# Will this change to a Trainium2 kernel pass its check?

The kernel runs 3 model parts in a row (aimv2, helium, llama1b) on the 8 cores of one Trainium2 chip. It is written with Tile and Bass and kept as a source tree under src/, which a build step joins into one file. The check builds it, runs it in the instruction-level simulator with the race detector on, and compares the outputs with a reference. The source before the change passes.

## The change

~~~diff
--- a/src/common/arena.py
+++ b/src/common/arena.py
@@ -20,12 +20,12 @@
     rows=(0, 1, 2, 3), q=4, k=5, v=6, table=7,
     scores=(0, 1, 2, 3), weights=(4, 7), mix=(5, 6), project=(7, 1, 2, 3),
     gate=(4, 4, 6, 4), up=(5, 5, 7, 5), hidden=(0, 1), down=((6, 7), (2, 3), (2, 3), (2, 3)),
-    fold=(2, 6, 2, 0), out=(2, 3, 0, 3),
+    fold=(2, 6, 2, 0), out=(2, 3, 3, 3),
 )
 HELIUM = SimpleNamespace(
     norm=(1, 0), raw=(6, 6, 4), swapped=(7, 7, 5), scores=((6, 7), (6, 7), (4, 5)), weights=(0, 1), project=(2, 6, 7),
 )
-LLAMA1B = SimpleNamespace(chain=3, qkv=2, past=2, values=2, keys=(2, 3, 4, 5))
+LLAMA1B = SimpleNamespace(chain=3, qkv=2, past=2, values=2, keys=(6, 7, 4, 5))
 class Arena:
     def __init__(self, nc, stack):
         self.nc = nc
--- a/src/helium/attention.py
+++ b/src/helium/attention.py
@@ -3,7 +3,7 @@
 from src.common.types import P
 from src.helium.config import HEADS
 def slot(t, h):
-    return (t * HEADS + h) % 3
+    return (t * HEADS + h) % 4
 def scores(k, b, t, h):
     nc, number, i, keys = k.nc, HELIUM.scores[t][h], t * HEADS + h, (t + 1) * P
     bank = k.bank[number]
--- a/src/helium/loads.py
+++ b/src/helium/loads.py
@@ -13,8 +13,7 @@
     k.stream.load("load_angles", loads)
 def load_front(k, b, after):
     low, high = rows(k, b, 0), rows(k, b, 1)
-    k.stream.load("load_helium", low[:1] + high, after=after)
-    k.stream.load("load_helium_kv", low[1:], queue="scalar", after=after)
+    k.stream.load("load_helium", [low[0], low[1], high[0], low[2], high[1], high[2]], after=after)
 def load_back(k, b, after):
     src = k.ins["helium_w_o"][:, :].rearrange("(k p) c -> p k c", p=P)
     k.stream.load("load_helium_o", pieces(b.wo, b.wo[:], src, 8), after=after)
--- a/src/helium/plan.py
+++ b/src/helium/plan.py
@@ -29,6 +29,7 @@
     **per(TILES * HEADS, "rinv", [P, 1], F32),
 }
 SOFTMAX = {**per(3, "P", [P, TILES * P], BF16), **per(3, "PT", [P, TILES, P], BF16)}
+FOURTH = {"P3": ([P, TILES * P], BF16), "PT3": ([P, TILES, P], BF16)}
 SQUARES = per(2, "sq", [P, KT, P], BF16)
 ROTARY = {"turnA": ([P, 3, P], F32), "turnB": ([P, 3, P], F32)}
 KEYS = {"turnK": ([P, P], F32)}
@@ -43,6 +44,7 @@
         self.lay(WEIGHTS, arena.WEIGHTS2, arena.WEIGHTS2_END)
         self.work_end = self.lay({**WORK, **KEYS}, arena.WORK2, arena.WORK2_END)
         self.lay(ROTARY, self.lay(SOFTMAX, arena.SOFTMAX1, arena.HEADS1), arena.HEADS1)
+        self.lay(FOURTH, arena.WEIGHTS1 + 6 * arena.K, arena.WEIGHTS1 + 8 * arena.K)
         self.lay(SQUARES, arena.HEADS1, arena.HIDDEN1)
         self.receive_end = self.receive(RECEIVE, receive_at, arena.RECEIVE_END)
 
--- a/src/llama1b/plan.py
+++ b/src/llama1b/plan.py
@@ -4,8 +4,8 @@
 from src.llama1b.config import HEAD, HEADS, KT, OUT, PAIRS, PAST, QUARTERS, ROWS, SEQS, TILES
 CACHE = {
     **per(2, "kc", [P, SEQS // 2, TILES, HEAD], BF16),
+    "keysT": ([P, PAIRS, PAST], BF16),
     "vc": ([P, SEQS, TILES, HEAD], BF16),
-    "keysT": ([P, PAIRS, PAST], BF16),
 }
 FRONT_A = {"wq": ([P, KT, HEADS * HEAD], BF16)}
 FRONT_B = {"wkv": ([P, CORES, 2, 2, HEAD], BF16)}
--- a/src/schedule.py
+++ b/src/schedule.py
@@ -96,23 +96,21 @@
         (turn, a, 3), (rotate, b, 0), (own, a, b, 0), (warm, 4, 3),
         (scores, b, 0, 0), (scores, b, 0, 1), (fold, a, 2), (send_z, a, 2), (warm, 4, 3), (divide, b, 0, 0), (weights, b, 0, 0, dve), (warm, 4, 1),
         (divide, b, 0, 1), (weights, b, 0, 1, dve), (warm, 4, 1), *mix(0),
-        (down, a, 3, dve, act), (send_down, a, 3), (a_up.squares, a, 0, act), (up, a, 0, 0), (a_fold.rows, a, 1),
-        (sq, a, b, 1, dve), (products, a, b, 1, 0), (sums, b, 1), (roots, b, 1), (products, a, b, 1, 1), (rounded, b, 1), (values, b, 1),
-        (a_up.sums, a, 0), (a_up.roots, a, 0),
+        (down, a, 3, dve, act), (send_down, a, 3), (a_up.squares, a, 0, act), (up, a, 0, 0), keys[0], (a_up.sums, a, 0), (a_up.roots, a, 0),
+        (up, a, 0, 1), (a_up.activate, a, 0), keys[1], (a_fold.rows, a, 1), (turn, a, 0), (warm, 3, 1),
         (h_project.run, b, 0), (l_loads.load_front, c, [b.mixR[0]]), (l_loads.load_cache, c, "k", [1], [b.mixR[0]]),
-        (swap, b, 1), (l_enter.pick, b, c), (l_enter.send, c), (table, b, 1), (rotate, b, 1), (own, a, b, 1),
-        (scores, b, 1, 0), (scores, b, 1, 1), keys[0], (fold, a, 3), (send_z, a, 3), keys[1], (up, a, 0, 1), (a_fold.rows, a, 2),
-        (l_enter.gain, c), (l_loads.load_cache, c, "v", [0, 1], [c.xR]), (l_loads.load_back, c, [c.xR]),
-        (divide, b, 1, 0), (divide, b, 1, 1), (l_qkv.products, c, 0), (l_enter.sums, c), (l_enter.roots, c), (a_up.activate, a, 0),
-        (l_qkv.tables, c), (l_qkv.scale_tables, c), (l_qkv.products, c, 1),
-        (l_qkv.rotate, c), (weights, b, 1, 0, act), (weights, b, 1, 1, act), keys[2], keys[3],
-        (l_scores.spread, c), *mix(1), (turn, a, 0), (a_fold.rows, a, 3), (outputs.send_first, a, b), (l_scores.scores, c), (sq, a, b, 2, dve),
+        (sq, a, b, 1, dve), (l_enter.pick, b, c), (l_enter.send, c), (products, a, b, 1, 0), (sums, b, 1), (roots, b, 1), (products, a, b, 1, 1),
+        (rounded, b, 1), (values, b, 1), (fold, a, 3), (send_z, a, 3), (swap, b, 1), (table, b, 1), keys[2], (a_fold.rows, a, 2),
+        (l_enter.gain, c), (l_loads.load_cache, c, "v", [0, 1], [c.xR]), (l_loads.load_back, c, [c.xR]), (rotate, b, 1), (own, a, b, 1),
+        (l_qkv.products, c, 0), (l_enter.sums, c), (l_enter.roots, c), (l_qkv.tables, c), (l_qkv.scale_tables, c), (l_qkv.products, c, 1),
+        (l_qkv.rotate, c), keys[3], (scores, b, 1, 0), (scores, b, 1, 1),
+        (l_scores.spread, c), (a_fold.rows, a, 3), (outputs.send_first, a, b), (warm, 2, 2), (l_scores.scores, c), (sq, a, b, 2, dve),
         (l_scores.exponents, c), (products, a, b, 2, 0), (sums, b, 2), (roots, b, 2), (products, a, b, 2, 1), (l_scores.divide, c), (rounded, b, 2),
         (l_mix.turn, c), (table, b, 2), (swap, b, 2), (values, b, 2),
-        (l_mix.values, c), (rotate, b, 2), (own, a, b, 2), (warm, 6, 2), (l_mix.lift, c), (l_mix.send, c),
-        (scores, b, 2, 0), (scores, b, 2, 1), (down, a, 0, dve, act), (send_down, a, 0), (divide, b, 2, 0), (divide, b, 2, 1),
-        (weights, b, 2, 0, dve), (weights, b, 2, 1, act), *mix(2), (outputs.store_first, a, b), (l_project.run, b, c), (h_project.run, b, 1), (fold, a, 0),
-        (a_fold.rows, a, 0), (warm, 3, 2), (h_project.run, b, 2),
+        (l_mix.values, c), (rotate, b, 2), (own, a, b, 2), (divide, b, 1, 0), (divide, b, 1, 1), (warm, 6, 2), (l_mix.lift, c), (l_mix.send, c),
+        (scores, b, 2, 0), (scores, b, 2, 1), (weights, b, 1, 0, dve), (weights, b, 1, 1, act), *mix(1), (divide, b, 2, 0), (divide, b, 2, 1),
+        (down, a, 0, dve, act), (send_down, a, 0), (weights, b, 2, 0, dve), (weights, b, 2, 1, act), *mix(2), (outputs.store_first, a, b),
+        (l_project.run, b, c), (h_project.run, b, 1), (fold, a, 0), (a_fold.rows, a, 0), (warm, 3, 2), (h_project.run, b, 2),
         (outputs.send_last, a, b, c), (outputs.store_last, a, b, c),
     ]
 
~~~

## Review

The diff changes bank tables in src/common/arena.py, where llama1b keys move from banks 2 and 3 to 6 and 7. Which arena constants bound WEIGHTS1, SOFTMAX1 and HEADS1?

~~~text
$ cat -n src/common/arena.py | sed -n '1,80p'
1	from types import SimpleNamespace
2	from src.common.types import BF16, F32, P
3	SLAB = 207 * 1024
4	BANKS = 8
5	K = 1024
6	ENTRY, ENTRY_KEYS, ENTRY_END = 0, 16 * K, 24 * K
7	WEIGHTS1, WEIGHTS1_END = 24 * K, 49 * K
8	WORK1, WORK1_END = 49 * K, 88 * K
9	SOFTMAX1 = WORK1
10	HEADS1 = WORK1 + 8 * K
11	HIDDEN1, HIDDEN1_END = WORK1 + 12 * K, WORK1 + 12 * K + 7040
12	DOWN1 = WORK1_END - 11 * K
13	WEIGHTS2, WEIGHTS2_END = 88 * K, 112 * K
14	TWIN2, TWIN2_END = WEIGHTS2 + 8 * K, WEIGHTS2 + 16 * K
15	WORK2, WORK2_END = 112 * K, 132 * K
16	CONSTS, CONSTS_END = 132 * K, 136 * K
17	RECEIVE, RECEIVE_END = 136 * K, 206 * K
18	assert RECEIVE_END <= SLAB
19	AIMV2 = SimpleNamespace(
20	    rows=(0, 1, 2, 3), q=4, k=5, v=6, table=7,
21	    scores=(0, 1, 2, 3), weights=(4, 7), mix=(5, 6), project=(7, 1, 2, 3),
22	    gate=(4, 4, 6, 4), up=(5, 5, 7, 5), hidden=(0, 1), down=((6, 7), (2, 3), (2, 3), (2, 3)),
23	    fold=(2, 6, 2, 0), out=(2, 3, 0, 3),
24	)
25	HELIUM = SimpleNamespace(
26	    norm=(1, 0), raw=(6, 6, 4), swapped=(7, 7, 5), scores=((6, 7), (6, 7), (4, 5)), weights=(0, 1), project=(2, 6, 7),
27	)
28	LLAMA1B = SimpleNamespace(chain=3, qkv=2, past=2, values=2, keys=(2, 3, 4, 5))
29	class Arena:
30	    def __init__(self, nc, stack):
31	        self.nc = nc
32	        self.slab = stack.enter_context(nc.sbuf_tensor("slab", [P, SLAB // 2], BF16))
33	        self.base = nc.sbuf_base - SLAB
34	        self.bank = [stack.enter_context(nc.psum_tensor(f"bank{i}", [P, 512], F32)) for i in range(BANKS)]
35	        self.used = {}
36	    def place(self, name, shape, dtype, at, end=SLAB):
37	        size = 2 if dtype == BF16 else 4
38	        for n in shape[1:]:
39	            size *= n
40	        assert at % 64 == 0 and at + size <= end, (name, at, size, end)
41	        tensor = self.nc.alloc_sbuf_tensor_at(name, list(shape), dtype, offset=self.base + at)
42	        self.used[name] = (at, at + size)
43	        return tensor, -(-(at + size) // 64) * 64
44	    def lay(self, places, at, end, prefix=""):
45	        out = {}
46	        for name, (shape, dtype) in places.items():
47	            out[name], at = self.place(prefix + name, shape, dtype, at, end)
48	        return out, at
49	def wide(bank):
50	    return bank.bitcast(BF16)
~~~

The arena puts WEIGHTS1 at 24K to 49K and HEADS1 at 57K, and place has no overlap check. From the FOURTH hunk of src/helium/plan.py (WEIGHTS1 plus 6K to plus 8K, 30K to 32K): do P3 and PT3 have the shapes of the SOFTMAX tiles, and what other groups does this plan lay?

~~~text
$ cat -n src/helium/plan.py | sed -n '1,75p'
1	from src.common import arena
2	from src.common.places import Places, per
3	from src.common.types import BF16, CORES, F32, P
4	from src.helium.config import COLUMNS, HEADS, KT, OUT, OUT_KT, TILES
5	WEIGHTS = {
6	    "wqkv": ([P, KT, COLUMNS], BF16),
7	    "wtwin": ([P, KT, COLUMNS], BF16),
8	    "wo": ([P, OUT_KT, OUT], BF16),
9	}
10	WORK = {
11	    "cosn": ([P, TILES, 64], BF16),
12	    "sinn": ([P, TILES, 64], BF16),
13	    "twice": ([P, 2, TILES, 64, 2], BF16),
14	    "angles": ([P, 2, TILES * P], BF16),
15	    "onesf": ([P, P], F32),
16	    "qkT": ([P, HEADS + 1, TILES * P], BF16),
17	    "v": ([P, TILES, P], BF16),
18	    **per(TILES, "zown", [P, 2, P], BF16),
19	    **per(TILES, "diag", [P, P], F32),
20	    **per(2, "qkb", [P, 3 * P], BF16),
21	    **per(TILES, "mixs", [P, HEADS, P], BF16),
22	    **per(TILES, "ys", [P, OUT], BF16),
23	    **per(TILES, "mean", [P, 1], F32),
24	    **per(TILES, "r", [P, 1], F32),
25	    **per(TILES, "rq", [P, 1], F32),
26	    **per(TILES * HEADS, "shift", [P, 1], F32),
27	    **per(TILES * HEADS, "nmax", [P, 1], F32),
28	    **per(TILES * HEADS, "rsum", [P, 1], F32),
29	    **per(TILES * HEADS, "rinv", [P, 1], F32),
30	}
31	SOFTMAX = {**per(3, "P", [P, TILES * P], BF16), **per(3, "PT", [P, TILES, P], BF16)}
32	SQUARES = per(2, "sq", [P, KT, P], BF16)
33	ROTARY = {"turnA": ([P, 3, P], F32), "turnB": ([P, 3, P], F32)}
34	KEYS = {"turnK": ([P, P], F32)}
35	RECEIVE = {
36	    **per(TILES, "mixR", [P, CORES, HEADS, P], BF16),
37	    **per(TILES, "yN", [P, CORES, OUT], BF16),
38	}
39	class Plan(Places):
40	    def __init__(self, arena_, receive_at):
41	        super().__init__(arena_, "h_")
42	        self.at = {}
43	        self.lay(WEIGHTS, arena.WEIGHTS2, arena.WEIGHTS2_END)
44	        self.work_end = self.lay({**WORK, **KEYS}, arena.WORK2, arena.WORK2_END)
45	        self.lay(ROTARY, self.lay(SOFTMAX, arena.SOFTMAX1, arena.HEADS1), arena.HEADS1)
46	        self.lay(SQUARES, arena.HEADS1, arena.HIDDEN1)
47	        self.receive_end = self.receive(RECEIVE, receive_at, arena.RECEIVE_END)
~~~

Following the same FOURTH hunk, which names WEIGHTS1: which plans in src/ place tensors at WEIGHTS1, WORK1, HEADS1, SOFTMAX1, ENTRY, WEIGHTS2 or WORK2, so that the other owners of 30K to 32K and of the reordered llama1b cache can be found?

~~~text
$ grep -rnE 'WEIGHTS1|WORK1|HEADS1|SOFTMAX1|ENTRY|HIDDEN1|DOWN1|WEIGHTS2|TWIN2|WORK2|class Free|\.used' src
src/aimv2/plan.py:5:ENTRY = {
src/aimv2/plan.py:62:        self.lay(ENTRY, arena.ENTRY, arena.ENTRY_KEYS)
src/aimv2/plan.py:63:        self.lay(TURNED, arena.ENTRY_KEYS, arena.ENTRY_END)
src/aimv2/plan.py:64:        self.lay(SQUARES, arena.ENTRY_KEYS, arena.ENTRY_END)
src/aimv2/plan.py:65:        self.lay(WEIGHTS, arena.WEIGHTS1, arena.WEIGHTS1_END)
src/aimv2/plan.py:66:        self.lay(SOFTMAX, arena.SOFTMAX1, arena.HEADS1)
src/aimv2/plan.py:67:        self.lay(HEADS, arena.HEADS1, arena.HIDDEN1)
src/aimv2/plan.py:68:        self.lay(ROWS, arena.HIDDEN1, arena.HIDDEN1_END)
src/aimv2/plan.py:69:        self.lay(WORK, arena.HIDDEN1_END, arena.DOWN1)
src/aimv2/plan.py:70:        self.lay(DOWN, arena.DOWN1, arena.WORK1_END)
src/common/arena.py:6:ENTRY, ENTRY_KEYS, ENTRY_END = 0, 16 * K, 24 * K
src/common/arena.py:7:WEIGHTS1, WEIGHTS1_END = 24 * K, 49 * K
src/common/arena.py:8:WORK1, WORK1_END = 49 * K, 88 * K
src/common/arena.py:9:SOFTMAX1 = WORK1
src/common/arena.py:10:HEADS1 = WORK1 + 8 * K
src/common/arena.py:11:HIDDEN1, HIDDEN1_END = WORK1 + 12 * K, WORK1 + 12 * K + 7040
src/common/arena.py:12:DOWN1 = WORK1_END - 11 * K
src/common/arena.py:13:WEIGHTS2, WEIGHTS2_END = 88 * K, 112 * K
src/common/arena.py:14:TWIN2, TWIN2_END = WEIGHTS2 + 8 * K, WEIGHTS2 + 16 * K
src/common/arena.py:15:WORK2, WORK2_END = 112 * K, 132 * K
src/common/arena.py:35:        self.used = {}
src/common/arena.py:42:        self.used[name] = (at, at + size)
src/common/gains.py:4:ENTRY = "aimv2_g_a"
src/common/gains.py:11:        self.entry, _ = arena_.place("gain_entry", [PARTS, STEP * P], BF16, arena.HIDDEN1, arena.HIDDEN1_END)
src/common/gains.py:16:    return (k.gains.entry, k.gains.entry[:], k.ins[ENTRY][:].rearrange("(a f) -> a f", a=PARTS))
src/llama1b/plan.py:46:        self.lay(CACHE, arena.ENTRY, arena.ENTRY_END)
src/llama1b/plan.py:47:        self.lay(FRONT_A, arena.TWIN2, arena.TWIN2_END)
src/llama1b/plan.py:48:        self.lay(SPREAD, self.lay(FRONT_B, arena.WEIGHTS1, arena.WEIGHTS1 + 4 * arena.K), arena.WEIGHTS1 + 6 * arena.K)
src/llama1b/plan.py:50:        self.lay(EARLY, work_at, arena.WORK2_END)
src/llama1b/plan.py:51:        rows = arena.HIDDEN1
src/helium/plan.py:43:        self.lay(WEIGHTS, arena.WEIGHTS2, arena.WEIGHTS2_END)
src/helium/plan.py:44:        self.work_end = self.lay({**WORK, **KEYS}, arena.WORK2, arena.WORK2_END)
src/helium/plan.py:45:        self.lay(ROTARY, self.lay(SOFTMAX, arena.SOFTMAX1, arena.HEADS1), arena.HEADS1)
src/helium/plan.py:46:        self.lay(SQUARES, arena.HEADS1, arena.HIDDEN1)
~~~

P3 and PT3 have the shapes of the helium SOFTMAX tiles, and the grep shows that src/aimv2/plan.py also uses WEIGHTS1 and the ENTRY area where llama1b CACHE is laid. The printed use of WEIGHTS1 leads here: which aimv2 tensors cover 30K to 32K and 0 to 24K?

~~~text
$ cat -n src/aimv2/plan.py | sed -n '1,76p'
1	from src.aimv2.config import HIDDEN, KT, PARTS, STEP, TILES, TOKENS
2	from src.common import arena
3	from src.common.places import Places, per
4	from src.common.types import BF16, CORES, F32, P
5	ENTRY = {
6	    **per(TILES, "x", [P, KT * P], BF16),
7	    **per(2, "junk", [P, KT * P], BF16),
8	    "diag": ([P, 2, TILES, P], BF16),
9	    "table": ([P, TOKENS], F32),
10	}
11	TURNED = {"hT": ([P, KT, TOKENS], BF16)}
12	SQUARES = per(TILES, "sq", [P, KT, P], BF16)
13	WEIGHTS = {
14	    **per(PARTS, "w1", [P, 2, STEP, P], BF16),
15	    "w1v": ([P, KT, P], BF16),
16	    "wo": ([P, KT, P], BF16),
17	    "wg": ([P, KT, HIDDEN], BF16),
18	    "wu": ([P, KT, HIDDEN], BF16),
19	    "wd": ([P, 3, KT * P], BF16),
20	}
21	SOFTMAX = {**per(TILES, "P", [P, TOKENS], BF16), **per(TILES, "PT", [P, TILES, P], BF16)}
22	HEADS = {
23	    "qT": ([P, TOKENS], BF16),
24	    "kT": ([P, TOKENS], BF16),
25	    "v": ([P, TILES, P], BF16),
26	}
27	ROWS = {
28	    **per(2, "tanh", [P, HIDDEN], F32),
29	    **per(2, "gate", [P, HIDDEN], F32),
30	    **per(2, "hid", [P, HIDDEN], BF16),
31	}
32	WORK = {
33	    "xs": ([P, TILES, P], BF16),
34	    **per(TILES, "mixs", [P, P], BF16),
35	    **per(TILES, "x1f", [P, P], F32),
36	    **per(TILES, "x1s", [P, P], BF16),
37	    **per(TILES, "ys", [P, P], BF16),
38	    **per(TILES, "yn", [P, P], BF16),
39	    "ssq": ([P, TILES], F32),
40	    "r": ([P, TILES], F32),
41	    "high": ([P, TILES], BF16),
42	    "low": ([P, TILES], F32),
43	    **per(TILES, "nmax", [P, 1], F32),
44	    **per(TILES, "rsum", [P, 1], F32),
45	    **per(TILES, "rinv", [P, 1], F32),
46	    **per(TILES, "mean", [P, 1], F32),
47	    **per(TILES, "rh", [P, 1], F32),
48	    **per(TILES, "c", [P, 1], F32),
49	}
50	DOWN = {**per(TILES, "dns", [P, KT, P], BF16), **per(TILES, "hidT", [P, 3, P], BF16)}
51	RECEIVE = {
52	    **per(TILES, "mixR", [P, CORES, P], BF16),
53	    **per(TILES, "x1R", [P, CORES, P], BF16),
54	    **per(TILES, "dnR", [P, CORES, P], BF16),
55	    **per(TILES - 1, "zR", [P, CORES, P], BF16),
56	    **per(TILES, "yN", [P, CORES, P], BF16),
57	}
58	class Plan(Places):
59	    def __init__(self, arena_):
60	        super().__init__(arena_, "a_")
61	        self.at = {}
62	        self.lay(ENTRY, arena.ENTRY, arena.ENTRY_KEYS)
63	        self.lay(TURNED, arena.ENTRY_KEYS, arena.ENTRY_END)
64	        self.lay(SQUARES, arena.ENTRY_KEYS, arena.ENTRY_END)
65	        self.lay(WEIGHTS, arena.WEIGHTS1, arena.WEIGHTS1_END)
66	        self.lay(SOFTMAX, arena.SOFTMAX1, arena.HEADS1)
67	        self.lay(HEADS, arena.HEADS1, arena.HIDDEN1)
68	        self.lay(ROWS, arena.HIDDEN1, arena.HIDDEN1_END)
69	        self.lay(WORK, arena.HIDDEN1_END, arena.DOWN1)
70	        self.lay(DOWN, arena.DOWN1, arena.WORK1_END)
71	        self.receive_end = self.receive(RECEIVE, arena.RECEIVE, arena.RECEIVE_END)
~~~

The earlier grep shows src/llama1b/plan.py laying CACHE at ENTRY and SPREAD and FRONT_B in WEIGHTS1 up to 6K. What are the shapes of keysT, vc and kc, and does anything of llama1b reach 30K?

~~~text
$ cat -n src/llama1b/plan.py | sed -n '1,70p'
1	from src.common import arena
2	from src.common.places import Places, per
3	from src.common.types import BF16, CORES, F32, P
4	from src.llama1b.config import HEAD, HEADS, KT, OUT, PAIRS, PAST, QUARTERS, ROWS, SEQS, TILES
5	CACHE = {
6	    **per(2, "kc", [P, SEQS // 2, TILES, HEAD], BF16),
7	    "vc": ([P, SEQS, TILES, HEAD], BF16),
8	    "keysT": ([P, PAIRS, PAST], BF16),
9	}
10	FRONT_A = {"wq": ([P, KT, HEADS * HEAD], BF16)}
11	FRONT_B = {"wkv": ([P, CORES, 2, 2, HEAD], BF16)}
12	BACK = {"wo": ([P, KT, OUT], BF16)}
13	EARLY = {
14	    "cosn": ([SEQS, 32], BF16),
15	    "sinn": ([SEQS, 32], BF16),
16	    "xs": ([P, 2, SEQS], BF16),
17	    "ownT": ([SEQS, QUARTERS, P], BF16),
18	    "mixq": ([P, QUARTERS, HEAD], BF16),
19	    "trigr": ([SEQS, 2, 2, 32], F32),
20	}
21	TURN_A = {"turnA": ([SEQS, HEADS + 1, HEAD], F32), "vnew": ([SEQS, HEAD], BF16)}
22	TURN_B = {"turnB": ([SEQS, HEADS + 1, HEAD], F32), "knew": ([P, SEQS], BF16)}
23	TURNED = {"turned": ([SEQS, HEADS + 1, HEAD], BF16)}
24	SPREAD = {
25	    "spread": ([P, PAIRS * (ROWS + 8)], BF16),
26	    "trig": ([SEQS, 2, 2, 32], F32),
27	}
28	TAIL = {
29	    "sq": ([P, KT, SEQS], BF16),
30	    "xg": ([P, KT, SEQS], BF16),
31	    "weights": ([ROWS, PAST + SEQS], BF16),
32	    "weightsT": ([P, TILES, ROWS], BF16),
33	    "mixs": ([P, 2, SEQS], BF16),
34	    "ys": ([SEQS, OUT], BF16),
35	    "mean": ([SEQS, 1], F32),
36	    "r": ([SEQS, 1], F32),
37	    "nmax": ([ROWS, 3], F32),
38	    "rsum": ([ROWS, 3], F32),
39	    "rinv": ([ROWS, 1], F32),
40	}
41	RECEIVE = {"xR": ([P, CORES, 2, SEQS], BF16), "mixR": ([P, CORES, 2, SEQS], BF16), "yN": ([SEQS, CORES, OUT], BF16)}
42	class Plan(Places):
43	    def __init__(self, arena_, work_at, receive_at):
44	        super().__init__(arena_, "l_")
45	        self.at = {}
46	        self.lay(CACHE, arena.ENTRY, arena.ENTRY_END)
47	        self.lay(FRONT_A, arena.TWIN2, arena.TWIN2_END)
48	        self.lay(SPREAD, self.lay(FRONT_B, arena.WEIGHTS1, arena.WEIGHTS1 + 4 * arena.K), arena.WEIGHTS1 + 6 * arena.K)
49	        self.lay(BACK, arena.RECEIVE, arena.RECEIVE + 8 * arena.K)
50	        self.lay(EARLY, work_at, arena.WORK2_END)
51	        rows = arena.HIDDEN1
52	        self.lay(TURN_A, rows, rows + 1408)
53	        self.lay(TURN_B, rows + 2 * 1408, rows + 3 * 1408)
54	        self.lay(TURNED, rows + 4 * 1408, rows + 4 * 1408 + 704)
55	        self.lay(TAIL, self.receive(RECEIVE, receive_at, arena.RECEIVE_END), arena.SLAB)
~~~

The plan sizes use KT, HEAD, PAIRS, PAST, SEQS, TILES and similar names imported from config files. What values do KT, TILES and similar names have in src/?

~~~text
$ grep -rnE '^(P|CORES|[A-Z_, ]+) = [^S]|keysT|\.vc\b|kc[01]|"kc"' src
src/main.py:2:EIGHT = ("core_a", "core_b", "hbm")
src/aimv2/config.py:1:TOKENS, WIDTH, HEAD, HIDDEN = 512, 1024, 128, 352
src/aimv2/config.py:2:TILES = TOKENS // 128
src/aimv2/config.py:3:ORDER = (1, 2, 3, 0)
src/aimv2/config.py:4:KT = WIDTH // 128
src/aimv2/config.py:5:PARTS, STEP = 2, 4
src/aimv2/config.py:6:EPS = 1e-05
src/aimv2/config.py:7:SCALE = 0.088388348
src/aimv2/config.py:8:GAIN_M = 8
src/aimv2/config.py:9:HID = ((0, 128), (128, 128), (256, 96))
src/aimv2/config.py:10:STAT = 0
src/aimv2/plan.py:5:ENTRY = {
src/aimv2/plan.py:11:TURNED = {"hT": ([P, KT, TOKENS], BF16)}
src/aimv2/plan.py:12:SQUARES = per(TILES, "sq", [P, KT, P], BF16)
src/aimv2/plan.py:13:WEIGHTS = {
src/aimv2/plan.py:21:SOFTMAX = {**per(TILES, "P", [P, TOKENS], BF16), **per(TILES, "PT", [P, TILES, P], BF16)}
src/aimv2/plan.py:22:HEADS = {
src/aimv2/plan.py:27:ROWS = {
src/aimv2/plan.py:32:WORK = {
src/aimv2/plan.py:50:DOWN = {**per(TILES, "dns", [P, KT, P], BF16), **per(TILES, "hidT", [P, 3, P], BF16)}
src/aimv2/plan.py:51:RECEIVE = {
src/aimv2/mlp_up.py:5:GATE, UP, TURN = AIMV2.gate, AIMV2.up, AIMV2.hidden
src/aimv2/qkv.py:5:Q, K, V, TABLE = AIMV2.q, AIMV2.k, AIMV2.v, AIMV2.table
src/outputs.py:20:    early = a.mixR + a.x1R + a.dnR + a.zR + a.yN[1:] + b.mixR + b.yN[:1] + [c.xR, c.mixR, *c.kc, c.vc, c.wo, c.wq, c.wkv, b.wo]
src/common/arena.py:3:SLAB = 207 * 1024
src/common/arena.py:4:BANKS = 8
src/common/arena.py:5:K = 1024
src/common/arena.py:6:ENTRY, ENTRY_KEYS, ENTRY_END = 0, 16 * K, 24 * K
src/common/arena.py:16:CONSTS, CONSTS_END = 132 * K, 136 * K
src/common/arena.py:17:RECEIVE, RECEIVE_END = 136 * K, 206 * K
src/common/gains.py:4:ENTRY = "aimv2_g_a"
src/common/gains.py:5:FIRST = (("aimv2_g_m", 8),)
src/common/gains.py:6:SECOND = (("helium_g_a", 16),)
src/common/gains.py:7:THIRD = "llama1b_g_a"
src/common/gains.py:8:PARTS, STEP, PAIRS = 2, 4, 8
src/common/stream.py:1:RING = 12
src/common/stream.py:2:WINDOW = 0
src/common/consts.py:3:NEG = -(2.0**100)
src/common/consts.py:4:STAT = (2.0**-8, 2.0**-10, 2.0**-11)
src/common/consts.py:5:PLACES = {
(110 lines in all)
~~~

FOURTH at 30K coincides with aimv2 wo (24K plus 2K, 2K, 2K: 30K to 32K). CACHE is reordered over aimv2 junk, diag, table, hT and sq. Hazards: these overlaps, PSUM banks 6 and 7 for keys, stream order, out bank 3, slot reuse. Does Places, imported by these plans, order overlapping tiles?

~~~text
$ cat -n src/common/places.py | sed -n '1,60p'
1	def per(n, name, shape, dtype):
2	    return {f"{name}{i}": (shape, dtype) for i in range(n)}
3	class Places:
4	    def __init__(self, arena_, prefix):
5	        self.arena, self.prefix = arena_, prefix
6	    def lay(self, places, at, end):
7	        tensors, at = self.arena.lay(places, at, end, self.prefix)
8	        for name, tensor in tensors.items():
9	            if name[-1].isdigit():
10	                self.__dict__.setdefault(name[:-1], []).append(tensor)
11	            else:
12	                self.__dict__[name] = tensor
13	        return at
14	    def receive(self, places, at, end):
15	        before = set(map(id, self.all_tensors()))
16	        at = self.lay(places, at, end)
17	        self.received = [t for t in self.all_tensors() if id(t) not in before]
18	        return at
19	    def all_tensors(self):
20	        out = []
21	        for name, value in self.__dict__.items():
22	            if name not in ("arena", "prefix", "received"):
23	                out += value if isinstance(value, list) else [value] if hasattr(value, "dtype") else []
24	        return out
~~~

The swap of keysT and vc in CACHE puts vc on the bytes where aimv2 lays hT and sq at 16K to 24K. The diff moves a_up.sums, a_up.roots and activate of tile 0, so which of these tiles do the steps in src/aimv2/mlp_up.py use?

~~~text
$ cat -n src/aimv2/mlp_up.py | sed -n '1,80p'
1	from src.aimv2.config import EPS, GAIN_M, HID, HIDDEN, KT, STAT, turn_of
2	from src.common import matmul, norms
3	from src.common.arena import AIMV2, wide
4	from src.common.types import ACT, ALU, P
5	GATE, UP, TURN = AIMV2.gate, AIMV2.up, AIMV2.hidden
6	def gains(k, p, lane, w, tiles):
7	    for i in tiles:
8	        g = k.consts.gains1[:, GAIN_M + i : GAIN_M + i + 1]
9	        if lane is k.act:
10	            n = lane.add(k.nc.scalar.activation(w[:, i, :], w[:, i, :], ACT.Copy, scale=g))
11	        else:
12	            n = lane.add(lane.engine.tensor_scalar(w[:, i, :], w[:, i, :], g, None, ALU.mult))
13	        p.at["gained", id(w), i] = n
14	    lane.over(w)
15	def squares(k, p, t, lane):
16	    p.at["squared", t] = norms.square(k, lane, p.sq[t][:], p.x1R[t][:])
17	    lane.over(p.x1R[t], p.sq[t])
18	def products(k, p, t, part):
19	    nc, i = k.nc, turn_of(t) % 2
20	    gate, up = k.bank[GATE[t]], k.bank[UP[t]]
21	    if part == 0:
22	        k.take(k.pe, GATE[t], UP[t])
23	    for j in range(part * KT // 2, (part + 1) * KT // 2):
24	        one = dict(start=j == 0, stop=j == KT - 1)
25	        k.pe.wait(p.at.get(("gained", id(p.wg), j)), p.at.get(("gained", id(p.wu), j)))
26	        nc.tensor.matmul(gate[:, 0:HIDDEN], p.x1R[t][:, j, :], p.wg[:, j, :], **one)
27	        inst = nc.tensor.matmul(up[:, 0:HIDDEN], p.x1R[t][:, j, :], p.wu[:, j, :], **one)
28	    p.at["multiplied", t] = k.pe.add(inst)
29	    k.pe.over(p.x1R[t], p.wg, p.wu, gate, up)
30	def sums(k, p, t):
31	    p.at["summed", t] = norms.sums(k, TURN[turn_of(t) % 2], p.sq[t], STAT, p.at["squared", t])
32	def roots(k, p, t):
33	    n = norms.root(k, TURN[turn_of(t) % 2], p.mean[t], p.rh[t], 4 * EPS, p.at["summed", t])
34	    p.at["rooted", t] = n
35	    k.dve.wait(n)
36	    p.at["halved", t] = k.dve.add(k.nc.vector.scalar_tensor_tensor(p.c[t][:], p.rh[t][:], 2.0, p.rh[t][:], ALU.mult, ALU.mult))
37	    k.dve.over(p.rh[t], p.c[t])
38	def activate(k, p, t):
39	    nc, i = k.nc, turn_of(t) % 2
40	    gate, up = k.bank[GATE[t]], k.bank[UP[t]]
41	    k.take(k.act, ("tanh", i))
42	    k.act.wait(p.at["multiplied", t], p.at["rooted", t])
43	    n = k.act.add(nc.scalar.activation(p.tanh[i][:], gate[:, 0:HIDDEN], ACT.Tanh, scale=p.rh[t][:]))
44	    k.act.over(p.rh[t])
45	    k.take(k.dve, ("gate", i), ("hid", i))
46	    k.dve.wait(n)
47	    n = k.dve.add(nc.vector.scalar_tensor_tensor(p.gate[i][:], p.tanh[i][:], 1.0, gate[:, 0:HIDDEN], ALU.add, ALU.mult))
48	    k.give(n, GATE[t], ("tanh", i))
49	    k.dve.over(gate, p.tanh[i])
50	    k.dve.wait(n, p.at["halved", t])
51	    n = k.dve.add(nc.vector.scalar_tensor_tensor(p.hid[i][:], up[:, 0:HIDDEN], p.c[t][:], p.gate[i][:], ALU.mult, ALU.mult))
52	    p.at["hidden", t] = k.give(n, UP[t], ("gate", i))
53	    k.dve.over(up, p.gate[i], p.c[t], p.hid[i])
54	def turn(k, p, t):
55	    nc, i = k.nc, turn_of(t) % 2
56	    bank = k.bank[TURN[i]]
57	    out = wide(bank)[:, 0 : 3 * P].rearrange("p (j c) -> p j c", j=3)
58	    k.take(k.pe, TURN[i])
59	    k.pe.wait(p.at["hidden", t])
60	    n = k.pe.add(matmul.turn_blocks(nc, out, p.hid[i], k.consts.ident, HID))
61	    k.give(n, ("hid", i))
62	    k.pe.over(p.hid[i])
63	    k.act.wait(n)
64	    k.act.add(nc.scalar.copy(p.hidT[t][:, 0:2, :], out[:, 0:2, :]))
65	    p.at["turned", t] = k.give(k.act.add(nc.scalar.copy(p.hidT[t][0:96, 2, :], out[0:96, 2, :])), TURN[i])
66	    k.act.over(bank, p.hidT[t])
~~~

The diff rewrites src/schedule.py around lines 96 to 116. What does the whole list before and around it hold, in particular the keys pieces, load_front, and the steps of aimv2 that precede the changed lines?

~~~text
$ cat -n src/schedule.py | sed -n '40,118p'
40	            play(k, "aimv2", aimv2(k, a, b, c))
41	            play(k, "helium", helium(k, a, b, c))
42	def enter(k, a, b, c):
43	    dve = k.dve
44	    turn, copy, squares = a_norm.turn, a_norm.copy, a_norm.squares
45	    return [
46	        (a_loads.load_entry, a),
47	        (consts.first,), CUT,
48	        (a_loads.load_index,), (a_loads.load_mlp, a), (h_loads.load_angles, b),
49	        (warm, 7, 4), (turn, a, 0), (copy, a, 0, dve), (squares, a, 0), (warm, 7, 3), CUT,
50	        (gains.turn, 7, 1), CUT,
51	        (turn, a, 1), (copy, a, 1, dve), (squares, a, 1), (turn, a, 2), (copy, a, 2, dve), (squares, a, 2),
52	        (turn, a, 3), (copy, a, 3, dve), (squares, a, 3), (warm, 7, 1), (a_norm.roots, a), (l_loads.load_cache, c, "k", [0], []),
53	        (a_loads.load_own, a),
54	        (consts.rest,), (h_weights.constants, b), CUT,
55	    ]
56	def aimv2(k, a, b, c):
57	    act, dve = k.act, k.dve
58	    scores, exponents, weights, copy, mix, send_mix = a_att.scores, a_att.exponents, a_att.weights, a_att.copy, a_att.mix, a_att.send
59	    project, send_x1 = a_project.run, a_project.send
60	    gain = lambda lane, w, tiles: (a_up.gains, a, lane, w, tiles)
61	    scale = lambda lane, half, tiles: (h_weights.scale, b, lane, half, tiles)
62	    sq, up, sums, roots = a_up.squares, a_up.products, a_up.sums, a_up.roots
63	    activate, turn, down, send_down = a_up.activate, a_up.turn, a_down.run, a_down.send
64	    queries, keys, values = a_qkv.copy_queries, a_qkv.copy_keys, a_qkv.copy_values
65	    return [
66	        (a_qkv.gains_qk, a), (a_qkv.gains_v, a), (a_norm.diagonals, a), (a_qkv.products_qk, a),
67	        (a_qkv.products_v, a, range(6)), (queries, a, 1, 1), (keys, a), (queries, a, 2, 2),
68	        (scores, a, 1), (a_qkv.products_v, a, (6, 7)), (scores, a, 2), (scores, a, 3), (exponents, a, 1), (values, a),
69	        (queries, a, 0, 1), (scores, a, 0), (exponents, a, 2),
70	        (warm, 4, 2), (weights, a, 1), (exponents, a, 3), (warm, 5, 2), (copy, a, 1, dve), (mix, a, 1), (send_mix, a, 1),
71	        (weights, a, 2), (warm, 6, 1), (copy, a, 2, act), (exponents, a, 0), (mix, a, 2), (send_mix, a, 2),
72	        (weights, a, 3), (warm, 5, 2), (copy, a, 3, dve), (mix, a, 3), (send_mix, a, 3),
73	        (gains.turn, 4, 2), (weights, a, 0), (warm, 6, 1), (copy, a, 0, act), (warm, 4, 3),
74	        (project, a, 1), (send_x1, a, 1), gain(dve, a.wg, range(3)), (mix, a, 0),
75	        (project, a, 2), (send_x1, a, 2), (send_mix, a, 0), gain(dve, a.wg, range(3, 8)), gain(act, a.wu, range(2)),
76	        (project, a, 3), (send_x1, a, 3), gain(dve, a.wu, range(4, 8)), gain(act, a.wu, range(2, 4)), (warm, 4, 6),
77	        (sq, a, 1, dve), (h_loads.load_front, b, [a.x1R[1]]),
78	        (up, a, 1, 0), (sums, a, 1), (roots, a, 1), (up, a, 1, 1), (activate, a, 1),
79	        (up, a, 2, 0), (sq, a, 2, dve), (turn, a, 1), (h_weights.twice, b), (sums, a, 2), (roots, a, 2), (warm, 2, 1),
80	        (down, a, 1, dve, act), (send_down, a, 1),
81	        (up, a, 2, 1), scale(dve, 0, range(5)), (activate, a, 2), (sq, a, 3, act), (up, a, 3, 0), scale(dve, 0, (5, 6, 7)),
82	        (sums, a, 3), (roots, a, 3), (turn, a, 2), scale(act, 1, (0,)), (project, a, 0), scale(dve, 1, (5, 6, 7)), (warm, 2, 3),
83	        (a_fold.run, a, 1), (a_fold.send, a, 1), (send_x1, a, 0), scale(act, 1, (1, 2, 3)), (down, a, 2, act, act), (send_down, a, 2), scale(act, 1, (4,)),
84	        (h_weights.add_up, b, (0, 1, 2, 3, 5, 6, 7, 4)), (up, a, 3, 1), (h_weights.angles, b, (7, 6)), (activate, a, 3), (warm, 7, 1),
85	    ]
86	def helium(k, a, b, c):
87	    act, dve = k.act, k.dve
88	    scores, divide, weights, keys = h_att.scores, h_att.divide, h_att.weights, l_cache.steps(k, c)
89	    up, turn, down, send_down, fold, send_z = a_up.products, a_up.turn, a_down.run, a_down.send, a_fold.run, a_fold.send
90	    sq, products, sums, roots, rounded = h_norm.squares, h_qkv.products, h_norm.sums, h_norm.roots, h_qkv.rounded
91	    swap, values, table, rotate, own = h_qkv.swap, h_qkv.values, h_norm.table, h_qkv.rotate, h_project.own_columns
92	    mix = lambda t: [(h_att.mix, b, t, 0), (h_att.mix, b, t, 1), (h_att.send, b, t)]
93	    return [
94	        (sq, a, b, 0, act), (h_loads.load_back, b, [a.zR[0]]), (l_loads.load_queries, c, [a.zR[0]]),
95	        (products, a, b, 0, 0), (sums, b, 0), (roots, b, 0), (products, a, b, 0, 1), (rounded, b, 0), (values, b, 0), (swap, b, 0), (table, b, 0),
96	        (turn, a, 3), (rotate, b, 0), (own, a, b, 0), (warm, 4, 3),
97	        (scores, b, 0, 0), (scores, b, 0, 1), (fold, a, 2), (send_z, a, 2), (warm, 4, 3), (divide, b, 0, 0), (weights, b, 0, 0, dve), (warm, 4, 1),
98	        (divide, b, 0, 1), (weights, b, 0, 1, dve), (warm, 4, 1), *mix(0),
99	        (down, a, 3, dve, act), (send_down, a, 3), (a_up.squares, a, 0, act), (up, a, 0, 0), (a_fold.rows, a, 1),
100	        (sq, a, b, 1, dve), (products, a, b, 1, 0), (sums, b, 1), (roots, b, 1), (products, a, b, 1, 1), (rounded, b, 1), (values, b, 1),
101	        (a_up.sums, a, 0), (a_up.roots, a, 0),
102	        (h_project.run, b, 0), (l_loads.load_front, c, [b.mixR[0]]), (l_loads.load_cache, c, "k", [1], [b.mixR[0]]),
103	        (swap, b, 1), (l_enter.pick, b, c), (l_enter.send, c), (table, b, 1), (rotate, b, 1), (own, a, b, 1),
104	        (scores, b, 1, 0), (scores, b, 1, 1), keys[0], (fold, a, 3), (send_z, a, 3), keys[1], (up, a, 0, 1), (a_fold.rows, a, 2),
105	        (l_enter.gain, c), (l_loads.load_cache, c, "v", [0, 1], [c.xR]), (l_loads.load_back, c, [c.xR]),
106	        (divide, b, 1, 0), (divide, b, 1, 1), (l_qkv.products, c, 0), (l_enter.sums, c), (l_enter.roots, c), (a_up.activate, a, 0),
107	        (l_qkv.tables, c), (l_qkv.scale_tables, c), (l_qkv.products, c, 1),
108	        (l_qkv.rotate, c), (weights, b, 1, 0, act), (weights, b, 1, 1, act), keys[2], keys[3],
109	        (l_scores.spread, c), *mix(1), (turn, a, 0), (a_fold.rows, a, 3), (outputs.send_first, a, b), (l_scores.scores, c), (sq, a, b, 2, dve),
110	        (l_scores.exponents, c), (products, a, b, 2, 0), (sums, b, 2), (roots, b, 2), (products, a, b, 2, 1), (l_scores.divide, c), (rounded, b, 2),
111	        (l_mix.turn, c), (table, b, 2), (swap, b, 2), (values, b, 2),
112	        (l_mix.values, c), (rotate, b, 2), (own, a, b, 2), (warm, 6, 2), (l_mix.lift, c), (l_mix.send, c),
113	        (scores, b, 2, 0), (scores, b, 2, 1), (down, a, 0, dve, act), (send_down, a, 0), (divide, b, 2, 0), (divide, b, 2, 1),
114	        (weights, b, 2, 0, dve), (weights, b, 2, 1, act), *mix(2), (outputs.store_first, a, b), (l_project.run, b, c), (h_project.run, b, 1), (fold, a, 0),
115	        (a_fold.rows, a, 0), (warm, 3, 2), (h_project.run, b, 2),
116	        (outputs.send_last, a, b, c), (outputs.store_last, a, b, c),
117	    ]
~~~

Places orders nothing. In src/aimv2/mlp_up.py line 16 writes sq[t] and line 31 reads it, and sq[0] begins at 16K, which is where vc now begins. load_cache for v names only c.xR. What does stream.load, in src/common/stream.py, wait for and count?

~~~text
$ cat -n src/common/stream.py | sed -n '1,80p'
1	RING = 12
2	WINDOW = 0
3	class Stream:
4	    def __init__(self, tc):
5	        self.tc, self.nc = tc, tc.nc
6	        self.ring = [tc.alloc_semaphore(f"load{i}") for i in range(RING)]
7	        self.total = [0] * RING
8	        self.next = 0
9	    def load(self, name, loads, queue="sync", after=()):
10	        done, count, engine, window = {}, {}, getattr(self.nc, queue), WINDOW
11	        with self.tc.tile_critical(name=name, done=done):
12	            if after:
13	                engine.keepalive_nop([engine.lower_ap(t[:]) for t in after])
14	                done[self.ring[self.next % RING], 16] = [t[:] for t in after]
15	            listed = {(self.next + j) % RING for j in range(len(loads))}
16	            for tensor, dst, src in loads:
17	                i, behind = self.next % RING, (self.next - window) % RING
18	                if window:
19	                    engine.wait_ge(self.ring[behind], count.get(behind, 0 if behind in listed else self.total[behind]))
20	                self.next += 1
21	                count[i] = count.get(i, 0) + 16
22	                self.total[i] += 16
23	                engine.dma_start(dst, src).then_inc(self.ring[i], 16)
24	                done.setdefault((self.ring[i], count[i]), []).append(tensor[:])
25	def pieces(tensor, dst, src, step):
26	    n = dst.shape[1]
27	    return [(tensor, dst[:, i : min(i + step, n)], src[:, i : min(i + step, n)]) for i in range(0, n, step)]
~~~

load starts its DMAs in a tile_critical section and lists the loaded tensors, and those of after, in done. Still open from the CACHE hunk and moved keys steps: which lines in src/llama1b read kc, write keysT, take and give key banks, and feed xR?

~~~text
$ grep -rnE 'kc\[|kc\b|keysT|KEYS|BANKS|def (steps|pick|send|load_cache|turn)|xR\b|xs\b|take\(.*(bank|KEY|key|number)|give\(.*(bank|KEY|key|number)|\.vc\b' src/llama1b
src/llama1b/mix.py:5:def turn(k, c):
src/llama1b/mix.py:35:            inst = nc.tensor.matmul(mix[32 * q : 32 * q + HEADS, block(g)], weights, c.vc[:, b, t, :], start=False, stop=last)
src/llama1b/mix.py:37:    pe.over(c.vnew, c.ownT, c.weightsT, c.vc)
src/llama1b/mix.py:55:    k.give(act.add(nc.scalar.copy(c.mixs[:], bank[:, 0 : 2 * SEQS].rearrange("p (h b) -> p h b", h=2))), BANK)
src/llama1b/mix.py:56:    act.over(bank, c.mixs)
src/llama1b/mix.py:57:def send(k, c):
src/llama1b/mix.py:58:    k.exchange.gather(c.mixR[:], c.mixs[:], "R p h b -> S p R h b")
src/llama1b/project.py:8:    matmul.accumulate(nc, out, [(c.mixR[:, i // 2, i % 2, :], c.wo[:, i, :]) for i in range(KT)], stop=False)
src/llama1b/project.py:10:    k.pe.over(c.mixR, c.wo, b.ys[0])
src/llama1b/plan.py:6:    **per(2, "kc", [P, SEQS // 2, TILES, HEAD], BF16),
src/llama1b/plan.py:8:    "keysT": ([P, PAIRS, PAST], BF16),
src/llama1b/plan.py:16:    "xs": ([P, 2, SEQS], BF16),
src/llama1b/plan.py:33:    "mixs": ([P, 2, SEQS], BF16),
src/llama1b/plan.py:41:RECEIVE = {"xR": ([P, CORES, 2, SEQS], BF16), "mixR": ([P, CORES, 2, SEQS], BF16), "yN": ([SEQS, CORES, OUT], BF16)}
src/llama1b/enter.py:6:def pick(k, b, c):
src/llama1b/enter.py:16:    k.give(k.act.add(nc.scalar.copy(c.xs[:], bank[:, 0 : 2 * SEQS].rearrange("p (j c) -> p j c", j=2))), BANK)
src/llama1b/enter.py:17:    k.act.over(bank, c.xs)
src/llama1b/enter.py:18:def send(k, c):
src/llama1b/enter.py:19:    k.exchange.gather(c.xR[:], c.xs[:], "R p j c -> S p R j c")
src/llama1b/enter.py:23:    c.at["gained"] = k.dve.add(k.nc.vector.tensor_tensor(out, c.xR[:], columns, ALU.mult))
src/llama1b/enter.py:25:    x = c.xR[:].rearrange("p r j c -> p (r j) c")
src/llama1b/enter.py:27:    k.dve.over(c.xR, c.sq)
src/llama1b/cache.py:4:BANKS = LLAMA1B.keys
src/llama1b/cache.py:5:def turn(k, c, first, number, lane, copy):
src/llama1b/cache.py:6:    nc, bank, half = k.nc, k.bank[number], c.kc[first // (PAIRS // 2)]
src/llama1b/cache.py:7:    k.take(k.pe, number)
src/llama1b/cache.py:17:    dst = c.keysT[:, first : first + 2, :].rearrange("p j (t c) -> p j t c", t=TILES)
src/llama1b/cache.py:18:    c.at["keys", first] = k.give(lane.add(copy(dst, out)), number)
src/llama1b/cache.py:19:    lane.over(bank, c.keysT)
src/llama1b/cache.py:20:def steps(k, c):
src/llama1b/cache.py:22:    return [(turn, c, 2 * i, BANKS[i], *(act, dve)[i % 2]) for i in range(4)]
src/llama1b/scores.py:39:        inst = nc.tensor.matmul(past[0:ROWS, :], c.spread[:, j * ROWS : (j + 1) * ROWS], c.keysT[:, j, :], **one)
src/llama1b/scores.py:44:    pe.over(c.spread, c.knew, c.keysT, past, new)
src/llama1b/loads.py:4:def load_cache(k, c, which, halves, after):
src/llama1b/loads.py:7:    both = [(c.kc[i], c.kc[i][:], src[:, i * n : (i + 1) * n]) for i in range(2)] if which == "k" else pieces(c.vc, c.vc[:], src, n)
~~~

Cache.py lines 6 to 19 show keys steps reading kc, taking and giving their bank, and enter.py line 16 gives pick's bank after xs is copied, before gather fills xR. Still open from slot and the moved divide steps: which lines take and give banks?

~~~text
$ grep -rnE 'slot\(|LLAMA1B\.|HELIUM\.|def (take|give)|take\(.*(BANK|number|"P|NEW|slot|raw|RAW|SWAP)|give\(.*("P|slot|number)|self\.(taken|given|free)' src
src/aimv2/norm.py:46:    k.take(k.pe, number)
src/aimv2/norm.py:53:    p.at["tabled"] = k.give(k.act.add(k.nc.scalar.copy(p.table[:], bank[:, 0:TOKENS])), number)
src/aimv2/project.py:8:    k.take(k.pe, number)
src/aimv2/project.py:15:    k.give(k.dve.add(nc.vector.tensor_copy(p.x1f[t][:], out)), number)
src/aimv2/fold.py:7:    k.take(k.pe, number)
src/aimv2/fold.py:12:    k.give(n, number)
src/aimv2/fold.py:19:    k.take(k.pe, number)
src/aimv2/fold.py:24:    k.give(k.act.add(nc.scalar.copy(p.yn[t][:], out)), number)
src/aimv2/attention.py:27:    k.give(k.act.add(k.nc.scalar.copy(p.mixs[t][:], bank[:, 0:P])), number)
src/common/gains.py:29:    k.take(k.pe, number)
src/common/gains.py:38:    k.give(k.dve.add(nc.vector.tensor_copy(columns[:], wide(bank)[:, 0 : rows + n * step])), number, f"gains{which}")
src/common/core.py:15:    def take(self, lane, *names):
src/common/core.py:24:    def give(self, mark, *names):
src/common/attention.py:18:    return k.give(n, number)
src/common/attention.py:28:    k.take(k.pe, number)
src/common/attention.py:38:    n = k.give(lane.add(inst), number)
src/common/attention.py:42:    k.take(k.pe, number)
src/common/exchange.py:10:        self.free = list(handle.sems)
src/common/exchange.py:11:        self.sent, self.count, self.sources = self.free.pop(0), 0, []
src/common/exchange.py:16:        sem = self.free.pop(0)
src/common/exchange.py:32:        sems = [self.free.pop(0) for _ in moves]
src/common/exchange.py:36:                self.cc.remote_dma(slot(rank), sent, remote_sem=sem, pid=root.pnc, routing_id=root.rid, dma_engine_mask=mask)
src/common/norms.py:20:    k.take(k.pe, number)
src/common/norms.py:28:    n = k.give(k.dve.add(add_eps(k.nc.vector, mean[:], bank[0:rows, 0:1], eps)), number)
src/llama1b/mix.py:4:BANK, MIX = LLAMA1B.chain, LLAMA1B.values
src/llama1b/mix.py:8:    k.take(pe, BANK)
src/llama1b/mix.py:45:    k.take(pe, BANK)
src/llama1b/project.py:4:BANK = LLAMA1B.chain
src/llama1b/project.py:7:    k.take(k.pe, BANK)
src/llama1b/enter.py:5:BANK = LLAMA1B.chain
src/llama1b/enter.py:8:    k.take(k.pe, BANK)
src/llama1b/cache.py:4:BANKS = LLAMA1B.keys
src/llama1b/cache.py:7:    k.take(k.pe, number)
src/llama1b/cache.py:18:    c.at["keys", first] = k.give(lane.add(copy(dst, out)), number)
src/llama1b/scores.py:5:TURN, PASTS, NEW = LLAMA1B.chain, LLAMA1B.past, LLAMA1B.chain
src/llama1b/scores.py:35:    k.take(pe, PASTS, NEW)
src/llama1b/qkv.py:5:BANK = LLAMA1B.qkv
src/llama1b/qkv.py:23:        k.take(k.pe, BANK)
src/helium/norm.py:12:    b.at["summed", t] = n = norms.sums(k, HELIUM.norm[t % 2], b.sq[t % 2], STAT, b.at["squared", t])
src/helium/norm.py:16:    n = norms.root(k, HELIUM.norm[t % 2], b.mean[t], b.r[t], EPS, b.at["summed", t])
(64 lines in all)
~~~

The listing (40 of 64 lines) shows takes of banks in cache.py, enter.py, mix.py, scores.py and common/norms.py, and gives in cache.py and common/norms.py among these. It did not reach the slot users in helium, nor the bodies of take and give in core.py, so those stay open.

## Verdict

1. The diff swaps keysT and vc, moves two key banks, adds a fourth softmax slot, merges a load and reorders steps. 2. aimv2 sq[0] starts at 16K, where vc now starts. norms.sums on it now and before precedes load_cache "v". That load names c.xR (stream.py 12-14); xR is gathered from xs, copied out of pick's bank (enter.py 8-19), and pick takes that bank on PE after sums. This likely orders the read before the DMA. 3. keysT now lies on junk, diag and table, which enter and the first aimv2 steps use; cache.py 7-19 writes it after a PE turn, much later. Their last readers were not read; likely ordered. 4. P3 (768 bytes) begins at 30K and PT3 (768 bytes) follows it, both on aimv2 wo (30K to 32K). Its last use in the schedule is project of tile 0 (line 82), before the helium list; SPREAD ends by 30K. 5. Key banks 6 and 7 are taken and given (cache.py 7, 18); keys[0] and keys[1] read kc[0] if PAIRS is 8, so the later load of half 1 is likely no blocker. Between scores and divide of tile 1, the llama1b banks read are 2 and 3, so nothing seen needs 6 or 7. 6. out bank 3 goes through take and give (fold.py 19-24). 7. Open: core.py bodies, slot users, rows(), and Tile's handling of the merged load. They weigh less than the closed chain; the kernel likely passes.

Forecast: passes.

## The check

~~~text
tile_stack_aimv2_helium_llama1b.py: 45 modules, 1639 lines
Relative error of output 0 in the simulator: 3.684e-03
Relative error of output 1 in the simulator: 6.046e-03
Relative error of output 2 in the simulator: 7.651e-03
1 passed
~~~

## What the pass rests on

The kernel passed, so none of the named hazards fires. The changed slot function returns modulo 4, while the schedule now puts scores of tile 2 ahead of weights of tile 1. Which steps in src/helium/attention.py take and give a slot, and would modulo 3 make two live heads share one?

~~~text
$ cat -n src/helium/attention.py | sed -n '1,60p'
1	from src.common import attention
2	from src.common.arena import HELIUM
3	from src.common.types import P
4	from src.helium.config import HEADS
5	def slot(t, h):
6	    return (t * HEADS + h) % 4
7	def scores(k, b, t, h):
8	    nc, number, i, keys = k.nc, HELIUM.scores[t][h], t * HEADS + h, (t + 1) * P
9	    bank = k.bank[number]
10	    k.take(k.pe, number)
11	    k.pe.wait(b.at["rotated", t])
12	    nc.tensor.matmul(bank[:, 0:keys], b.qkT[:, h, t * P : keys], b.qkT[:, HEADS, 0:keys], start=True, stop=False)
13	    n = k.pe.add(nc.tensor.matmul(bank[:, t * P : keys], k.consts.ident[:], k.consts.causal[:], start=False, stop=True))
14	    k.pe.over(b.qkT)
15	    k.take(k.act, ("P", slot(t, h)))
16	    scale = (b.rq[t], b.at["scale", t], b.shift[i])
17	    b.at["powered", i] = attention.exponents(k, number, keys, b.nmax[i], b.P[slot(t, h)], b.rsum[i], n, scale)
18	    k.act.over(b.rq[t])
19	def divide(k, b, t, h):
20	    i = t * HEADS + h
21	    b.at["divided", i] = attention.divide(k, (t + 1) * P, b.P[slot(t, h)], b.rsum[i], b.rinv[i], b.at["powered", i])
22	def weights(k, b, t, h, lane):
23	    number, i, keys, s = HELIUM.weights[h], t * HEADS + h, (t + 1) * P, slot(t, h)
24	    n = attention.turn(k, number, keys, b.P[s], b.at.get(("divided", i)))
25	    k.give(n, ("P", s))
26	    k.take(lane, ("PT", s))
27	    b.at["copied", i] = attention.copy(k, number, keys, b.PT[s], n, lane)
28	def mix(k, b, t, h):
29	    number, i, s = HELIUM.scores[t][h], t * HEADS + h, slot(t, h)
30	    bank = k.bank[number]
31	    n = attention.mix(k, number, (t + 1) * P, b.v, b.PT[s], b.at["copied", i], b.at["scaled", t])
32	    k.give(n, ("PT", s))
33	    k.act.wait(n)
34	    k.give(k.act.add(k.nc.scalar.copy(b.mixs[t][:, h, :], bank[:, 0:P])), number)
35	    k.act.over(bank, b.mixs[t])
36	def send(k, b, t):
37	    k.exchange.gather(b.mixR[t][:], b.mixs[t][:], "R p h c -> S p R h c")
~~~

The slot question also depends on take and give, which the earlier listing placed at lines 15 and 24 of src/common/core.py. What does take wait for when a name has been taken but not yet given?

~~~text
$ cat -n src/common/core.py | sed -n '1,70p'
1	from src.common.arena import Arena
2	from src.common.consts import Consts
3	from src.common.lanes import Lanes
4	from src.common.stream import Stream
5	class Core(Lanes):
6	    def __init__(self, tc, ins, outs, stack):
7	        super().__init__(tc)
8	        self.nc, self.ins, self.outs = tc.nc, ins, outs
9	        self.arena = Arena(tc.nc, stack)
10	        self.bank = self.arena.bank
11	        self.consts = Consts(self.arena, self.touched)
12	        self.stream = Stream(tc)
13	        self.exchange = None
14	        self.held, self.busy = {}, set()
15	    def take(self, lane, *names):
16	        self.wait_for(lane, *names)
17	        for name in names:
18	            if isinstance(name, int):
19	                assert name not in self.busy, f"bank {name} is still in use"
20	                self.busy.add(name)
21	    def wait_for(self, lane, *names):
22	        assert not self.busy & set(names), f"of banks {names} one is still in use"
23	        lane.wait(*(self.held.get(name) for name in names))
24	    def give(self, mark, *names):
25	        for name in names:
26	            self.held[name] = mark
27	            self.busy.discard(name)
28	        return mark
~~~

The listing also placed takes and gives of helium heads in src/common/attention.py at lines 18 to 42. Which tiles do these helpers read and write, and on which engine?

~~~text
$ cat -n src/common/attention.py | sed -n '1,60p'
1	from src.common import matmul, softmax
2	from src.common.arena import wide
3	from src.common.types import ALU, P
4	def exponents(k, number, keys, nmax, weights, total, scored, scale=None):
5	    nc, bank = k.nc, k.bank[number]
6	    k.dve.wait(scored)
7	    n = k.dve.add(softmax.negated_max(nc, nmax[:], bank[:, 0:keys]))
8	    factor, shift = 1.0, nmax
9	    if scale:
10	        factors, ready, shift = scale
11	        k.dve.wait(n, ready)
12	        n = k.dve.add(nc.vector.tensor_scalar(shift[:], nmax[:], factors[:], None, ALU.mult))
13	        k.dve.over(nmax, factors)
14	        factor = factors[:]
15	    k.act.wait(n)
16	    n = k.act.add(softmax.exponents(nc, weights[:, 0:keys], bank[:, 0:keys], shift[:], total[:], factor))
17	    k.act.over(bank, shift, weights, total)
18	    return k.give(n, number)
19	def turned(bank, keys):
20	    return wide(bank)[:, 0:keys].rearrange("p (j c) -> p j c", c=P)
21	def divide(k, keys, weights, total, inverse, powered):
22	    k.dve.wait(powered)
23	    n = softmax.divide(k, weights[:, 0:keys], total[:], inverse[:])
24	    k.dve.over(weights, total, inverse)
25	    return n
26	def turn(k, number, keys, weights, divided):
27	    bank = k.bank[number]
28	    k.take(k.pe, number)
29	    k.pe.wait(divided)
30	    n = k.pe.add(matmul.turn_blocks(k.nc, turned(bank, keys), weights, k.consts.ident, matmul.even_blocks(keys // P)))
31	    k.pe.over(weights, bank)
32	    return n
33	def copy(k, number, keys, out, ready, lane):
34	    bank = k.bank[number]
35	    lane.wait(ready)
36	    src, dst = turned(bank, keys), out[:, 0 : keys // P, :]
37	    inst = k.nc.scalar.copy(dst, src) if lane is k.act else k.nc.vector.tensor_copy(dst, src)
38	    n = k.give(lane.add(inst), number)
39	    lane.over(bank, out)
40	    return n
41	def mix(k, number, keys, values, weights, *ready):
42	    k.take(k.pe, number)
43	    k.pe.wait(*ready)
44	    pairs = [(values[:, j, :], weights[:, j, :]) for j in range(keys // P)]
45	    n = k.pe.add(matmul.accumulate(k.nc, k.bank[number][:, 0:P], pairs))
46	    k.pe.over(weights, values, k.bank[number])
47	    return n
~~~

Take asserts on banks alone (core.py lines 18 to 20); for a slot it only hands the last mark given, if any, to lane.wait. With modulo 3, heads (1,0) and (2,1) are both slot 2, and scores (2,1) is scheduled before weights (1,0) gives it. Does the check report this sharing of P2?

The fourth slot keeps heads of tile 1 and tile 2 apart now that both scores of tile 2 stand before weights of tile 1. With modulo 3, index 5, head (2,1), takes slot 2 while index 2, head (1,0), still holds it. The take at attention.py line 15 finds no mark given for P2, so the exponents write on ACT is not ordered with the PE turn of head (1,0), which waits for its divide on DVE. The race detector should report P2.

~~~diff
--- a/src/helium/attention.py
+++ b/src/helium/attention.py
@@ -3,7 +3,7 @@
 from src.common.types import P
 from src.helium.config import HEADS
 def slot(t, h):
-    return (t * HEADS + h) % 4
+    return (t * HEADS + h) % 3
 def scores(k, b, t, h):
     nc, number, i, keys = k.nc, HELIUM.scores[t][h], t * HEADS + h, (t + 1) * P
     bank = k.bank[number]
~~~

Likely a data race: the race detector should name h_P2, with the ACT exponents write of head (2,1) against the PE read of head (1,0), and the build itself should succeed.

~~~text
tile_stack_aimv2_helium_llama1b.py: 45 modules, 1639 lines
E   concourse.bass_interp.WorkerRaceCondition: Worker process crashed during simulation: 2 (exit code 1), 3 (exit code 1), 4 (exit code 1), 5 (exit code 1), 6 (exit code 1), 7 (exit code 1), 8 (exit code 1)
E   Worker 2 raised bass_rust.RaceCondition: Single-core race (core 1)
E   WRITE(timed_kernel/h_P2_280) without proper synchronization with prior op READ(timed_kernel/h_P2_280) which is PE instruction #801, but this WRITE is only synchronized with PE instructions through #800.
E   Prior Instruction I-2764 :  PE Matmult wait:S[dve]>=168 out=[dt.bfloat16@bank0_set:[[1024, 128], [1, 128]]] in=[dt.bfloat16@timed_kernel/ident_94_set:[[128, 128], [1, 128]], dt.bfloat16@timed_kernel/h_P2_280_set:[[384, 128], [1, 128]]] start_tensor_calc=True stop_tensor_calc=True is_transpose=True tile_size=(128, 128) tile_position=(0, 0)  layer=timed_kernel
E   Current Instruction I-2763 : ACT Activation wait:S[pe]>=127 out=[dt.bfloat16@timed_kernel/h_P2_280_set:[[384, 128], [1, 384]], dt.float32@timed_kernel/h_rsum5_270_set:[[1, 128], [1, 1]]] in=[dt.float32@bank5_set:[[512, 128], [1, 384]], dt.float32@timed_kernel/h_shift5_258_set:[[1, 128], [1, 1]], dt.float32@timed_kernel/h_rq2_252_set:[[1, 128], [1, 1]], 0] func=ActivationFunctionType.Exp  update:S[act]++1 layer=timed_kernel
E   Prior READ AP: PhysicalAccessPattern(ap=[[384, 128], [1, 128]], offset=0, dtype=dt.bfloat16, dynamic_ap_info=None, memref='timed_kernel/h_P2_280', memsetref='timed_kernel/h_P2_280_set', shape_register=None, bass_ap=None)
E   Current WRITE AP: PhysicalAccessPattern(ap=[[384, 128], [1, 384]], offset=0, dtype=dt.bfloat16, dynamic_ap_info=None, memref='timed_kernel/h_P2_280', memsetref='timed_kernel/h_P2_280_set', shape_register=None, bass_ap=None)
E   Shadow view of prior READ:278
E   Shadow view of current WRITE:1346
E   Prior Instruction Traceback:
E     File "test_sim_stack_aimv2_helium_llama1b.py", line 1161, in test_tile_stack_aimv2_helium_llama1b
E       _rtest()
E     File "test_sim_stack_aimv2_helium_llama1b.py", line 867, in test_tile_stack_aimv2_helium_llama1b
E       _ret = tile_stack_aimv2_helium_llama1b_kernel(tc, ins, outs)
E     File "src/main.py:14, in tile_stack_aimv2_helium_llama1b_kernel
E       schedule__run(tc, ins, outs)
E     File "src/schedule.py:41, in schedule__run
E       common_play__play(k, "helium", schedule__helium(k, a, b, c))
E     File "src/common/play.py:17, in common_play__play
E       flush()
E     File "src/common/play.py:10, in flush
E       fn(k, *args)
E     File "src/helium/attention.py:24, in helium_attention__weights
E       n = common_attention__turn(k, number, keys, b.P[s], b.at.get(("divided", i)))
E     File "src/common/attention.py:30, in common_attention__turn
E       n = k.pe.add(common_matmul__turn_blocks(k.nc, common_attention__turned(bank, keys), weights, k.consts.ident, common_matmul__even_blocks(keys // common_types__P)))
E     File "src/common/matmul.py:12, in common_matmul__turn_blocks
E       inst = nc.tensor.transpose(out[0:w, j, :], src[:, first : first + w], ident[0:rows, 0:rows])
E   Current Instruction Traceback:
E     File "test_sim_stack_aimv2_helium_llama1b.py", line 1161, in test_tile_stack_aimv2_helium_llama1b
E       _rtest()
E     File "test_sim_stack_aimv2_helium_llama1b.py", line 867, in test_tile_stack_aimv2_helium_llama1b
E       _ret = tile_stack_aimv2_helium_llama1b_kernel(tc, ins, outs)
E     File "src/main.py:14, in tile_stack_aimv2_helium_llama1b_kernel
E       schedule__run(tc, ins, outs)
E     File "src/schedule.py:41, in schedule__run
E       common_play__play(k, "helium", schedule__helium(k, a, b, c))
E     File "src/common/play.py:17, in common_play__play
E       flush()
E     File "src/common/play.py:10, in flush
...
E     File "src/common/softmax.py:5, in common_softmax__exponents
E       return nc.scalar.activation(out, scores, common_types__ACT.Exp, bias=negated, scale=scale, accum_out=total)
E   caused by RuntimeError: in instruction I-2763: OpDebugInfo(OpDebugInfoData { op_name: None, tensorizer_id: None, filename: Some("tile_stack_aimv2_helium_llama1b.py"), lineno: Some(318), bass_funcname: Some("common_softmax__exponents"), kernel_name: Some("test_tile_stack_aimv2_helium_llama1b:timed_kernel"), 
E   (The other workers' errors are in this exception's `raised`, and on stderr.)
1 failed
~~~

## Why

The change schedules both scores of helium tile 2 before weights of tile 1. In src/helium/attention.py, slot modulo 4 gives head (1,0) slot 2 and head (2,1) slot 1, so they use different P tiles. With modulo 3 both use P2, and the run failed with RaceCondition on h_P2: the ACT exponents write was not ordered after the PE transpose read in weights. In src/common/core.py the busy assertion covers banks, not slots. The runs do not isolate the swap of vc and keysT, the key banks, the out bank or the merged load.

In these versions, P-slot reuse held where the earlier head's weights stood in the schedule before the scores of the next head on that slot, and failed where those scores came first.

Read before the verdict: src/common/arena.py:1-80, src/helium/plan.py:1-75, src/aimv2/plan.py:1-76, src/llama1b/plan.py:1-70, src/common/places.py:1-60, src/aimv2/mlp_up.py:1-80, src/schedule.py:40-118, src/common/stream.py:1-80.
